# Will this change to a Trainium2 kernel pass its check?

The kernel runs 3 model parts in a row (tinystar, lstm, stablelm) on the 8 cores of one Trainium2 chip. It is written with Tile and Bass and kept as a source tree under src/, which a build step joins into one file. The check builds it, runs it in the instruction-level simulator with the race detector on, and compares the outputs with a reference. The source before the change passes.

## The change

~~~diff
--- a/src/duet.py
+++ b/src/duet.py
@@ -14,7 +14,7 @@
     def drive(self, i, quarters, step=(0, 1)):
         return lambda s: cell.drive(s, self.arena, self.c, self.ls, i, quarters, step)
     def second_drive(self, s):
-        s.pe.wait(s.dve, 2)
+        s.pe.wait(s.dve, s.dve.n)
         self.drive(0, range(4), (1,))(s)
     def by_step(self, n):
         return lambda s: s.give(("inputs", n // 2), s.dve, cell.by_step(s, s.dve, self.ls, n // 2, n % 2))
@@ -41,33 +41,31 @@
         low, high = (0, 1), (2, 3)
         return (
             (self.pump(2), self.second_drive, self.own_inputs(0), self.by_step(2), self.by_step(3), self.drive(1, low), self.turn(1)),
-            (self.pump(2), self.own_inputs(1), self.drive(1, high), self.turn(1)),
-            (self.pump(2), self.project(0), self.first_rows, self.by_step(4), self.by_step(5), self.drive(2, low), self.turn(1)),
-            (self.pump(2), self.own_inputs(2), self.drive(2, high), self.statistics, self.by_step(6), self.by_step(7), self.turn(1)),
-            (self.pump(2), self.own_inputs(3), self.turned, self.drive(3, low), self.turn(1)),
-            (self.pump(2), self.drive(3, high), self.qkv(0)),
-            (self.pump(2), self.qkv(1), self.project(1)),
-            (self.pump(2), self.qkv(2), self.project(2)),
+            (self.pump(2), self.own_inputs(1), self.drive(1, high), self.turn(3)),
+            (self.pump(2), self.project(0), self.first_rows, self.by_step(4), self.turn(3)),
+            (self.pump(2), self.by_step(5), self.own_inputs(2), self.drive(2, low), self.drive(2, high), self.statistics, self.turn(1)),
+            (self.pump(2), self.turned, self.by_step(6), self.turn(3)),
+            (self.pump(2), self.by_step(7), self.own_inputs(3), self.drive(3, low), self.drive(3, high), self.turn(1)),
+            (self.pump(2), self.qkv(0), self.project(1), self.turn(2)),
+            (self.pump(2), self.qkv(1), self.project(2), self.turn(2)),
         )
     def sends(self):
         ls, sl, gather = self.ls, self.sl, self.exchange.gather
         inputs = lambda n: lambda: start.send_inputs(ls, self.exchange, n)
-        tokens = lambda n: lambda: self.outputs.tokens(self.exchange, ls, n)
         rows = lambda i: lambda: self.outputs.rows(self.exchange, ls, i)
-        return ((inputs(4), inputs(5)), (inputs(6), inputs(7)), (lambda: gather(sl.x[:], ls.first[:]),), (tokens(0), tokens(1)),
-                (tokens(2), tokens(3), rows(0)), (tokens(4), tokens(5)), (tokens(6), tokens(7), rows(1)), (rows(2),))
+        return ((inputs(4),), (inputs(5),), (lambda: gather(sl.x[:], ls.first[:]), inputs(6)), (inputs(7),), (rows(0),), (), (rows(1),), (rows(2),))
     def run(self, x, outputs):
         self.outputs = outputs
         lanes, arena, c, ls, sl = self.lanes, self.arena, self.c, self.ls, self.sl
         start.turned(lanes, arena, c, ls, x, self.exchange)
         start.start_state(lanes, arena, c, ls)
-        with Section(lanes, "wait") as s:
-            self.keys.turn(s, 5)
         for n, (pieces, sends) in enumerate(zip(self.pieces(), self.sends())):
-            steps.run(lanes, arena, c, ls, n, self.exchange, pieces, sends)
+            steps.run(lanes, arena, c, ls, n, self.exchange, self.turn(3), pieces, sends)
             if n == 3:
                 norm.power(lanes, c, sl)
+        outputs.tokens(self.exchange, ls)
         with Section(lanes, "last_rows") as s:
+            self.qkv(2)(s)
             self.stream.pump(s, len(self.stream.loads) - self.stream.sent)
             self.keys.turn(s, 32 - self.keys.next)
             self.spread(s)
--- a/src/lstm/steps.py
+++ b/src/lstm/steps.py
@@ -1,14 +1,14 @@
 from src.common.order import Section
 from src.lstm import cell
-def run(lanes, arena, c, p, n, exchange, pieces, after):
+def run(lanes, arena, c, p, n, exchange, wait, pieces, after):
     i, t = divmod(n, 2)
     with Section(lanes, f"step{n}") as s:
         if n == 0:
             state = p.h0t
             first, ready = cell.back(s, arena, p, 0, 0, state)
-            for k in range(2):
-                cell.by_step(s, s.dve, p, 0, k)
-            s.pe.wait(s.dve, 1)
+            wait(s)
+            ready, _ = (cell.by_step(s, s.dve, p, 0, k) for k in range(2))
+            s.pe.wait(s.dve, ready)
             cell.drive(s, arena, c, p, 0, range(4), (0,))
             first = ready = s.pe.n
         else:
--- a/src/outputs.py
+++ b/src/outputs.py
@@ -1,7 +1,6 @@
 from src.common.types import BF16, P
 from src.lstm.config import SEQS, STEPS
 from src.tinystar.config import D
-PARTS = 8
 class Outputs:
     def __init__(self, nc, outs):
         self.nc, self.outs = nc, outs
@@ -9,9 +8,8 @@
         self.y1 = [nc.dram_tensor(f"y1all{i}", [SEQS, 8, 2 * P], BF16, addr_space="Shared") for i in range(STEPS // 2)]
     def buffers(self):
         return [self.y0[:, :, :], *(t[:, :, :] for t in self.y1)]
-    def tokens(self, exchange, ls, n):
-        cols = slice(n * D // PARTS, (n + 1) * D // PARTS)
-        exchange.gather(self.y0[:, :, cols], ls.y0[:, cols])
+    def tokens(self, exchange, ls):
+        exchange.gather(self.y0[:, :, :], ls.y0[:])
     def rows(self, exchange, ls, i):
         exchange.gather(self.y1[i][:, :, :], ls.y1[i][:].rearrange("b t u -> b (t u)"))
     def store(self, n):
--- a/src/schedule.py
+++ b/src/schedule.py
@@ -4,7 +4,7 @@
 from src.common.order import Lanes, Section
 from src.common.stream import Stream
 from src.duet import Duet
-from src.outputs import PARTS, Outputs
+from src.outputs import Outputs
 from src.lstm import load as lstm_load
 from src.lstm.config import STEPS
 from src.lstm.plan import Plan as LstmPlan
@@ -14,7 +14,7 @@
 from src.tinystar import layers as tinystar
 from src.tinystar import load as tinystar_load
 from src.tinystar.plan import Plan as TinystarPlan
-SENDS = 2 + STEPS + STEPS + 1 + PARTS + STEPS // 2 + 2 + 1
+SENDS = 2 + STEPS + STEPS + 1 + 1 + STEPS // 2 + 2 + 1
 def all_loads(ins, c, ts, ls, sl):
     first, second = tinystar_load.loads(ins, ts, 0), tinystar_load.loads(ins, ts, 1)
     halves = stablelm_load.cache(sl.keys, ins["stablelm_k_past"], 2)
~~~

## Review

The diff moves key turns, by_step calls, the qkv pieces and the token sends, and changes the waits in step 0. This first look at src/duet.py asks which method each moved piece calls and which waits each one carries before the change.

~~~text
$ cat -n src/duet.py | sed -n '1,80p'
1	from src.common import norm
2	from src.common.order import Section
3	from src.lstm import cell, project, start, steps
4	from src.stablelm import attend, heads, load, output
5	class Duet:
6	    def __init__(self, lanes, arena, c, ls, sl, keys, stream, exchange):
7	        self.lanes, self.arena, self.c, self.ls, self.sl, self.stream, self.exchange = lanes, arena, c, ls, sl, stream, exchange
8	        self.keys = keys
9	        self.own = [lanes.dma(f"own{i}") for i in range(5)]
10	    def turn(self, n):
11	        return lambda s: self.keys.turn(s, n)
12	    def pump(self, n):
13	        return lambda s: self.stream.pump(s, n)
14	    def drive(self, i, quarters, step=(0, 1)):
15	        return lambda s: cell.drive(s, self.arena, self.c, self.ls, i, quarters, step)
16	    def second_drive(self, s):
17	        s.pe.wait(s.dve, 2)
18	        self.drive(0, range(4), (1,))(s)
19	    def by_step(self, n):
20	        return lambda s: s.give(("inputs", n // 2), s.dve, cell.by_step(s, s.dve, self.ls, n // 2, n % 2))
21	    def own_inputs(self, i):
22	        def piece(s):
23	            s.sp.wait(s.dve, s.dve.n)
24	            project.own_columns(s, self.c, self.ls, i, self.own[i])
25	        return piece
26	    def project(self, i):
27	        return lambda s: project.pair(s, self.arena, self.c, self.ls, i, 7)
28	    def first_rows(self, s):
29	        project.first_rows(s, self.arena, self.c, self.ls, 6)
30	    def statistics(self, s):
31	        heads.statistics(s, self.sl)
32	        load.own_input(s, self.c, self.sl, self.own[4])
33	    def turned(self, s):
34	        heads.turned(s, self.arena, self.c, self.sl)
35	    def qkv(self, part):
36	        return lambda s: heads.project(s, self.arena, self.c, self.sl, part)
37	    def spread(self, s):
38	        n = heads.rotate(s, self.sl)
39	        heads.spread(s, self.arena, self.c, self.sl, n)
40	    def pieces(self):
41	        low, high = (0, 1), (2, 3)
42	        return (
43	            (self.pump(2), self.second_drive, self.own_inputs(0), self.by_step(2), self.by_step(3), self.drive(1, low), self.turn(1)),
44	            (self.pump(2), self.own_inputs(1), self.drive(1, high), self.turn(1)),
45	            (self.pump(2), self.project(0), self.first_rows, self.by_step(4), self.by_step(5), self.drive(2, low), self.turn(1)),
46	            (self.pump(2), self.own_inputs(2), self.drive(2, high), self.statistics, self.by_step(6), self.by_step(7), self.turn(1)),
47	            (self.pump(2), self.own_inputs(3), self.turned, self.drive(3, low), self.turn(1)),
48	            (self.pump(2), self.drive(3, high), self.qkv(0)),
49	            (self.pump(2), self.qkv(1), self.project(1)),
50	            (self.pump(2), self.qkv(2), self.project(2)),
51	        )
52	    def sends(self):
53	        ls, sl, gather = self.ls, self.sl, self.exchange.gather
54	        inputs = lambda n: lambda: start.send_inputs(ls, self.exchange, n)
55	        tokens = lambda n: lambda: self.outputs.tokens(self.exchange, ls, n)
56	        rows = lambda i: lambda: self.outputs.rows(self.exchange, ls, i)
57	        return ((inputs(4), inputs(5)), (inputs(6), inputs(7)), (lambda: gather(sl.x[:], ls.first[:]),), (tokens(0), tokens(1)),
58	                (tokens(2), tokens(3), rows(0)), (tokens(4), tokens(5)), (tokens(6), tokens(7), rows(1)), (rows(2),))
59	    def run(self, x, outputs):
60	        self.outputs = outputs
61	        lanes, arena, c, ls, sl = self.lanes, self.arena, self.c, self.ls, self.sl
62	        start.turned(lanes, arena, c, ls, x, self.exchange)
63	        start.start_state(lanes, arena, c, ls)
64	        with Section(lanes, "wait") as s:
65	            self.keys.turn(s, 5)
66	        for n, (pieces, sends) in enumerate(zip(self.pieces(), self.sends())):
67	            steps.run(lanes, arena, c, ls, n, self.exchange, pieces, sends)
68	            if n == 3:
69	                norm.power(lanes, c, sl)
70	        with Section(lanes, "last_rows") as s:
71	            self.stream.pump(s, len(self.stream.loads) - self.stream.sent)
72	            self.keys.turn(s, 32 - self.keys.next)
73	            self.spread(s)
74	            self.project(3)(s)
75	        outputs.rows(self.exchange, ls, 3)
76	        outputs.store(0)
77	        with Section(lanes, "decode") as s:
78	            d = attend.Decode(s, arena, c, sl)
79	            d.prepare()
80	            for g in range(4):
~~~

src/duet.py shows keys.turn, cell.by_step, cell.drive, project.own_columns and heads.project as the callees, with explicit waits just in second_drive and own_inputs. This look at src/common/order.py asks how give, claim, wait, hand and done are counted and ordered.

~~~text
$ cat -n src/common/order.py | sed -n '1,67p'
1	class Lane:
2	    def __init__(self, engine, sem):
3	        self.engine, self.sem, self.n, self.seen = engine, sem, 0, {}
4	    def mark(self, inst, by=1):
5	        inst.then_inc(self.sem, by)
6	        self.n += by
7	        return self.n
8	    def wait(self, other, n):
9	        if n > self.seen.get(other, 0):
10	            self.engine.wait_ge(other.sem, n)
11	            self.seen[other] = n
12	    def wait_self(self):
13	        self.wait(self, self.n)
14	class Lanes:
15	    def __init__(self, tc):
16	        nc = tc.nc
17	        self.tc, self.nc = tc, nc
18	        self.pe = Lane(nc.tensor, tc.alloc_semaphore("lane_pe"))
19	        self.act = Lane(nc.scalar, tc.alloc_semaphore("lane_act"))
20	        self.dve = Lane(nc.vector, tc.alloc_semaphore("lane_dve"))
21	        self.pool = Lane(nc.gpsimd, tc.alloc_semaphore("lane_pool"))
22	        self.sp = Lane(nc.sync, None)
23	        self.dmas = []
24	    def dma(self, name):
25	        lane = Lane(None, self.tc.alloc_semaphore(name))
26	        self.dmas.append(lane)
27	        return lane
28	class Section:
29	    def __init__(self, lanes, name):
30	        self.lanes, self.name, self.keys, self.credits, self.arrivals = lanes, name, {}, {}, {}
31	        self.ends, self.hands = {}, []
32	        self.pe, self.act, self.dve, self.pool, self.sp = lanes.pe, lanes.act, lanes.dve, lanes.pool, lanes.sp
33	    def _all(self):
34	        return [self.pe, self.act, self.dve, self.pool, self.sp, *self.lanes.dmas]
35	    def __enter__(self):
36	        for lane in self._all():
37	            lane.n, lane.seen = 0, {}
38	        self.guard = self.lanes.tc.tile_critical(name=self.name, done=self.keys)
39	        self.guard.__enter__()
40	        return self
41	    def done(self, lane, *tensors):
42	        self.ends.setdefault(lane, {}).update((t.name, t) for t in tensors)
43	    def hand(self, lane, *tensors, skip=0):
44	        self.hands.append((lane, lane.n + skip, tensors))
45	    def give(self, what, lane, n=None):
46	        self.credits.setdefault(what, []).append((lane, lane.n if n is None else n))
47	    def claim(self, lane, *what):
48	        for one in what:
49	            for other, n in self.credits.pop(one, ()):
50	                lane.wait(other, n)
51	    def arrived(self, lane, tensor):
52	        for dma, n in self.arrivals.get(tensor.name, ()):
53	            lane.wait(dma, n)
54	    def load(self, lane, out, in_, *tensors, engine=None, run=None):
55	        cap = {"max_dma_last_dim": run} if run else {}
56	        n = lane.mark((engine or self.lanes.nc.sync).dma_start(out=out, in_=in_, **cap), 16)
57	        if tensors:
58	            self.done(lane, *tensors)
59	        return n
60	    def __exit__(self, *args):
61	        if args[0] is None:
62	            for lane, n, tensors in self.hands:
63	                self.keys.setdefault((lane.sem, min(n, lane.n)), []).extend(t[:] for t in tensors)
64	            for lane in self._all():
65	                if lane.n:
66	                    self.keys.setdefault((lane.sem, lane.n), []).extend(t[:] for t in self.ends.get(lane, {}).values())
67	        return self.guard.__exit__(*args)
~~~

src/duet.py imports src/stablelm/heads.py, with project called from the moved qkv pieces. This look asks which banks and waits the qkv parts carry, as qkv(2) moves behind the token send.

~~~text
$ cat -n src/stablelm/heads.py | sed -n '1,70p'
1	from src.common import norm
2	from src.common.types import P, Act, Alu, Axis
3	from src.stablelm.config import BATCH, E, EPS, GROUPS, HALF, HEADS, KT, OWN, PER, ROT
4	def halves(p):
5	    x = p.x[:].rearrange("b r n -> b (r n)")
6	    return [x[:, h * 512:(h + 1) * 512] for h in range(2)]
7	def statistics(s, p):
8	    norm.stats(s, halves(p), p, EPS)
9	    s.done(s.dve, p.x)
10	def turned(s, arena, c, p):
11	    ready = [norm.centre(s, p.xn[:, h * 512:(h + 1) * 512], x, p) for h, x in enumerate(halves(p))]
12	    s.done(s.dve, p.mv, p.rstd, p.xn, p.x)
13	    for h, lane in enumerate((s.dve, s.act)):
14	        ps = arena.bank16(6 + h)
15	        n = norm.turn(s, c, 6 + h, ps, [p.xn[:, k * P:(k + 1) * P] for k in range(4 * h, 4 * h + 4)], ready[h])
16	        lane.wait(s.pe, n)
17	        for k in (*range(4 * h, 4 * h + 4), *range(8 + 4 * h, 12 + 4 * h)):
18	            i = k % 4
19	            norm.scale(s, lane, p.ht[:, k, :], ps[:, i * P:(i + 1) * P], p.vec[:, k:k + 1], p.vec[:, KT + k:KT + k + 1])
20	        s.give(6 + h, lane)
21	        s.done(lane, p.ht, p.vec, arena.pairs[3])
22	    s.done(s.pe, p.xn, c.ident, arena.pairs[3])
23	def project(s, arena, c, p, n):
24	    nc = s.lanes.nc
25	    bank, cols = 6 + n % 2, slice(n * OWN, (n + 1) * OWN)
26	    s.claim(s.pe, bank)
27	    ps = arena.bank(bank)[:, 0:OWN]
28	    for k in range(KT):
29	        nc.tensor.matmul(ps, lhsT=p.ht[:, k, :], rhs=p.w[n][:, k, :], start=k == 0, stop=False)
30	    k = s.pe.mark(nc.tensor.matmul(ps, lhsT=c.ones[:, 0:P], rhs=p.bias[:, cols], start=False, stop=True))
31	    lane, do = (s.dve, nc.vector.tensor_copy) if n % 2 else (s.act, nc.scalar.copy)
32	    lane.wait(s.pe, k)
33	    s.give(bank, lane, lane.mark(do(p.qkv[:, cols], ps)))
34	    s.done(s.pe, p.ht, p.w[n], p.bias, c.ones, arena.pairs[3])
35	    s.done(lane, p.qkv, arena.pairs[3])
36	def rotate(s, p):
37	    nc = s.lanes.nc
38	    x = p.qkv[:, 0:2 * OWN].rearrange("p (h t r) -> p h t r", h=2 * HEADS, r=ROT)[:, :, 0:2, :]
39	    a, b = (p.rot[:, i, :].rearrange("p (h t r) -> p h t r", t=2, r=ROT) for i in range(2))
40	    s.dve.mark(nc.vector.tensor_tensor(a, x, p.cs[:, 0:2, :].unsqueeze(1).to_broadcast([P, 2 * HEADS, 2, ROT]), Alu.mult))
41	    for t in range(2):
42	        one = p.cs[:, 2 + t:3 + t, :].to_broadcast([P, 2 * HEADS, ROT])
43	        s.dve.mark(nc.vector.tensor_tensor(b[:, :, t, :], x[:, :, 1 - t, :], one, Alu.mult))
44	    s.dve.wait_self()
45	    n = s.dve.mark(nc.vector.tensor_tensor(x, a, b, Alu.add))
46	    s.dve.wait_self()
47	    q, k = p.qkv[:, 0:OWN], p.qkv[:, OWN:2 * OWN]
48	    s.dve.mark(nc.vector.tensor_tensor(k, q, k, Alu.mult))
49	    s.dve.wait_self()
50	    s.dve.mark(nc.vector.tensor_reduce(p.stat[:, 7, :], k.rearrange("p (h e) -> p h e", e=E), axis=Axis.X, op=Alu.add))
51	    s.act.wait(s.dve, n)
52	    for t in range(2):
53	        n = s.act.mark(nc.scalar.copy(p.qd[:, :, t * E:(t + 1) * E], q.rearrange("p (h e) -> p h e", e=E)))
54	    s.done(s.dve, p.qkv, p.rot, p.cs)
55	    s.done(s.act, p.qkv, p.qd)
56	    return n
57	def regroup(s, p, ps, values, out, picks, rows=slice(0, P)):
58	    nc, n = s.lanes.nc, rows.stop - rows.start
59	    spread = p.conv[:, picks, 0:n].rearrange("p (c j) -> p c j", j=PER)
60	    cols = n // PER
61	    first = rows.start // PER
62	    wide = values[:, first:first + cols].unsqueeze(2).to_broadcast([P, cols, PER])
63	    k = s.dve.mark(nc.vector.tensor_tensor(spread, wide, p.place[:].unsqueeze(1).to_broadcast([P, cols, PER]), Alu.mult))
64	    s.pe.wait(s.dve, k)
65	    k = s.pe.mark(nc.tensor.matmul(ps[rows, 0:GROUPS], lhsT=p.conv[:, picks, 0:n], rhs=p.quarter[:], start=True, stop=True))
66	    s.dve.wait(s.pe, k)
67	    k = s.dve.mark(nc.vector.tensor_copy(out[rows], ps[rows, 0:GROUPS]))
68	    s.done(s.pe, p.conv, p.quarter)
69	    s.done(s.dve, p.conv, p.place, p.stat)
70	    return k
~~~

Section zeroes its counts and credits. Open hazards: last_rows loads over what qkv(2) reads, and spread in qkv(2)'s bank. src/common/stream.py may show: how does pump order a load behind readers?

~~~text
$ cat -n src/common/stream.py | sed -n '1,42p'
1	RING = 10
2	class Load:
3	    def __init__(self, tensor, *copies, run=None):
4	        self.tensor, self.copies, self.names, self.run = tensor, copies, [tensor.name], run
5	    def over(self, *tensors):
6	        self.names += [t.name for t in tensors]
7	        return self
8	class Slots:
9	    def __init__(self, tensors):
10	        self.tensors, self.put, self.got = tensors, 0, 0
11	    def free(self, s, *tensors):
12	        s.hand(s.pe, *tensors)
13	        for t in tensors:
14	            s.give(t.name, s.pe)
15	    def load(self, view):
16	        self.put += 1
17	        t = self.tensors[(self.put - 1) % len(self.tensors)]
18	        return Load(t, (t[:], view))
19	    def halves(self, low, high):
20	        load = self.load(low)
21	        half = load.tensor.shape[0] // 2
22	        return Load(load.tensor, (load.tensor[0:half], low), (load.tensor[half:], high))
23	    def take(self):
24	        self.got += 1
25	        return self.tensors[(self.got - 1) % len(self.tensors)]
26	class Stream:
27	    def __init__(self, lanes):
28	        self.lanes = lanes
29	        self.rings = [lanes.dma(f"ring{i}") for i in range(RING)]
30	        self.loads, self.sent = [], 0
31	    def add(self, loads):
32	        self.loads += loads
33	    def pump(self, s, n=1):
34	        for load in self.loads[self.sent:self.sent + n]:
35	            lane = self.rings[self.sent % RING]
36	            s.sp.wait(lane, lane.n)
37	            s.claim(s.sp, *load.names)
38	            for out, in_ in load.copies:
39	                s.load(lane, out, in_, run=load.run)
40	            s.hand(lane, load.tensor)
41	            s.arrivals.setdefault(load.tensor.name, []).append((lane, lane.n))
42	            self.sent += 1
~~~

The diff names all_loads and SENDS in src/schedule.py, which the lines so far have not shown in full. This look asks in which order the stream loads come.

~~~text
$ cat -n src/schedule.py | sed -n '1,50p'
1	from src.common.arena import Arena
2	from src.common.consts import Consts
3	from src.common.exchange import Exchange
4	from src.common.order import Lanes, Section
5	from src.common.stream import Stream
6	from src.duet import Duet
7	from src.outputs import PARTS, Outputs
8	from src.lstm import load as lstm_load
9	from src.lstm.config import STEPS
10	from src.lstm.plan import Plan as LstmPlan
11	from src.stablelm import load as stablelm_load
12	from src.stablelm.keys import Keys
13	from src.stablelm.plan import Plan as StablelmPlan
14	from src.tinystar import layers as tinystar
15	from src.tinystar import load as tinystar_load
16	from src.tinystar.plan import Plan as TinystarPlan
17	SENDS = 2 + STEPS + STEPS + 1 + PARTS + STEPS // 2 + 2 + 1
18	def all_loads(ins, c, ts, ls, sl):
19	    first, second = tinystar_load.loads(ins, ts, 0), tinystar_load.loads(ins, ts, 1)
20	    halves = stablelm_load.cache(sl.keys, ins["stablelm_k_past"], 2)
21	    keys = [halves[i:i + 2] for i in range(0, len(halves), 2)]
22	    values = stablelm_load.cache(sl.values, ins["stablelm_v_past"], 2)
23	    w_q, w_k, w_v, w_o = stablelm_load.weights(ins, sl)
24	    slots = ts.slots.tensors
25	    w_back, w_in, h0a, h0b, c0, *rest = lstm_load.loads(ins, c, ls)
26	    start = [c0.over(slots[6]), *rest, w_v.over(slots[6]), h0a.over(slots[0]), w_q.over(slots[0]), h0b.over(slots[1]), w_k.over(slots[1])]
27	    wkv, w_q1, w_o1 = second[:3]
28	    return [*first, wkv, *keys[0], w_q1, w_o1, *second[3:9], w_back, w_in, *keys[1], *keys[2], *keys[3], *second[9:], *keys[4], *start,
29	            *(half for pair in keys[5:] for half in pair), *values, w_o]
30	def run(tc, ins, outs):
31	    nc = tc.nc
32	    arena, lanes = Arena(nc), Lanes(tc)
33	    ts, ls, sl = TinystarPlan(arena), LstmPlan(arena), StablelmPlan(arena)
34	    outputs = Outputs(nc, outs)
35	    c = Consts(lanes, arena)
36	    stream = Stream(lanes)
37	    stream.add(all_loads(ins, c, ts, ls, sl))
38	    keys = Keys(lanes, arena, c, sl)
39	    buffers = [*(t[:] for t in (*ts.kvall, *ls.xt, *ls.state, sl.x, *sl.mixall, sl.y2all)), *outputs.buffers()]
40	    vectors = lanes.dma("sl_vectors")
41	    with Exchange(tc, SENDS, buffers) as exchange:
42	        def between():
43	            with Section(lanes, "sl_small") as s:
44	                stablelm_load.small(s, ins, sl, vectors)
45	        def before_last():
46	            with Section(lanes, "sl_columns") as s:
47	                stablelm_load.columns(s, arena, c, sl, 4)
48	        tinystar.run(lanes, arena, c, ts, stream, exchange, ins, between, before_last, keys)
49	        Duet(lanes, arena, c, ls, sl, keys, stream, exchange).run(ts.x, outputs)
50	    nc.sync.dma_start(out=outs[2][:, :], in_=sl.y2all[:].rearrange("b r n -> b (r n)"))
~~~

src/stablelm/heads.py reads p.w and p.bias and writes p.qkv in project, and their placement has not been shown. This look at src/stablelm/plan.py asks where w, keys, qkv and x lie in the arena.

~~~text
$ cat -n src/stablelm/plan.py | sed -n '1,49p'
1	from src.common.types import BF16, F32, P
2	from src.stablelm.config import BATCH, CHUNK, GROUPS, HALF, HEADS, KT, OWN, PER, ROT, RUN
3	KB = 1024
4	VALUES = (("ring", 18 * KB), ("ring", 27 * KB), ("ring", 36 * KB), ("ring", 45 * KB), ("raw", 0), ("ring", 0), ("ring", 54 * KB), ("raw", 8 * KB))
5	class Plan:
6	    def __init__(self, arena):
7	        const = arena.region("const", skip=14 * KB + 512)
8	        self.rows = const.take("sl_rows", [2 * KT, P], BF16)
9	        self.vec = const.take("sl_vec", [P, 2 * KT], F32)
10	        self.bias = const.take("sl_bias", [1, 3 * OWN], BF16)
11	        self.cs16 = const.take("sl_cs16", [P, 4, ROT], BF16)
12	        self.cs = const.take("sl_cs", [P, 4, ROT], F32)
13	        self.stack = const.take("sl_stack", [P, OWN // HEADS], BF16)
14	        self.place = const.take("sl_place", [P, PER], F32)
15	        self.quarter = const.take("sl_quarter", [P, GROUPS], F32)
16	        self.w = [arena.region("ring", skip=skip * KB).take(f"sl_w{n}", [P, KT, OWN], BF16) for n, skip in (("q", 0), ("k", 9), ("v", 54))]
17	        self.w_o = arena.region("ring", skip=9 * KB).take("sl_w_o", [P, KT, OWN], BF16)
18	        keys = arena.region("keys")
19	        self.keys = [keys.take(f"sl_k{i}", [P, CHUNK, RUN], BF16) for i in range(BATCH // CHUNK)]
20	        self.values = [arena.region(name, skip=skip).take(f"sl_v{i}", [P, CHUNK, RUN], BF16) for i, (name, skip) in enumerate(VALUES)]
21	        early = arena.region("act")
22	        self.x = early.take("sl_x", [P, 8, P], BF16)
23	        self.xown = early.take("sl_xown", [P, OWN], BF16)
24	        self.st = early.take("sl_st", [P, 2, 6], F32)
25	        self.mv = early.take("sl_mv", [P, 2], F32)
26	        self.rstd = early.take("sl_rstd", [P, 1], F32)
27	        self.stat = early.take("sl_stat", [P, 8, GROUPS], F32)
28	        early = arena.region("act", skip=3 * KB)
29	        self.qkv = early.take("sl_qkv", [P, 3 * OWN], F32)
30	        self.rot = early.take("sl_rot", [P, 2, 8 * 2 * ROT], F32)
31	        self.qd = early.take("sl_qd", [P, HEADS, P], BF16)
32	        self.qx = early.take("sl_qx", [P, 8, BATCH], BF16)
33	        self.xn = arena.region("act", skip=43904).take("sl_xn", [P, HALF], BF16)
34	        late = arena.region("act", skip=12 * KB)
35	        self.quarters = late.take("sl_quarters", [P, GROUPS, P], F32)
36	        self.turned = late.take("sl_turned", [P, GROUPS, P], F32)
37	        self.back = late.take("sl_back", [P, GROUPS, P], BF16)
38	        self.weights = late.take("sl_weights", [P, GROUPS, P], BF16)
39	        self.px = [late.take(f"sl_px{g}", [P, 2, 8, PER], BF16) for g in range(GROUPS)]
40	        self.y2all = late.take("sl_y2all", [P, 8, OWN], BF16)
41	        self.ht = arena.region("act", skip=26112).take("sl_ht", [P, KT, P], BF16)
42	        late = arena.region("act", skip=26112)
43	        self.m1 = late.take("sl_m1", [P, HEADS, P], BF16)
44	        self.mix32 = late.take("sl_mix32", [P, OWN], F32)
45	        self.mixb = late.take("sl_mixb", [P, OWN], BF16)
46	        self.mixt = [late.take(f"sl_mixt{i}", [P, 2, P // 2], BF16) for i in range(2)]
47	        self.y2 = late.take("sl_y2", [P, OWN], BF16)
48	        self.conv = late.take("sl_conv", [P, 2, P], F32)
49	        self.mixall = [late.take(f"sl_mixall{i}", [P, 8, 2, P // 2], BF16) for i in range(2)]
~~~

The first 70 lines of src/stablelm/heads.py ended with regroup, before spread. This look asks which banks, waits and columns of qkv spread uses in the section that now also holds qkv(2).

~~~text
$ cat -n src/stablelm/heads.py | sed -n '57,93p'
57	def regroup(s, p, ps, values, out, picks, rows=slice(0, P)):
58	    nc, n = s.lanes.nc, rows.stop - rows.start
59	    spread = p.conv[:, picks, 0:n].rearrange("p (c j) -> p c j", j=PER)
60	    cols = n // PER
61	    first = rows.start // PER
62	    wide = values[:, first:first + cols].unsqueeze(2).to_broadcast([P, cols, PER])
63	    k = s.dve.mark(nc.vector.tensor_tensor(spread, wide, p.place[:].unsqueeze(1).to_broadcast([P, cols, PER]), Alu.mult))
64	    s.pe.wait(s.dve, k)
65	    k = s.pe.mark(nc.tensor.matmul(ps[rows, 0:GROUPS], lhsT=p.conv[:, picks, 0:n], rhs=p.quarter[:], start=True, stop=True))
66	    s.dve.wait(s.pe, k)
67	    k = s.dve.mark(nc.vector.tensor_copy(out[rows], ps[rows, 0:GROUPS]))
68	    s.done(s.pe, p.conv, p.quarter)
69	    s.done(s.dve, p.conv, p.place, p.stat)
70	    return k
71	def spread(s, arena, c, p, ready):
72	    nc = s.lanes.nc
73	    n = s.dve.mark(nc.vector.memset(p.qx[:], 0.0))
74	    s.pe.wait(s.act, ready)
75	    for u, (lane, do) in enumerate(((s.dve, nc.vector.tensor_copy), (s.act, nc.scalar.copy))):
76	        ps = arena.bank16(6 + u)
77	        s.claim(s.pe, 6 + u)
78	        for i in range(2):
79	            last = nc.tensor.transpose(ps[:, i * P:(i + 1) * P], p.qd[:, 2 * u + i, :], c.ident[:])
80	        k = s.pe.mark(last)
81	        lane.wait(s.pe, k)
82	        lane.wait(s.dve, n)
83	        src = ps[:, 0:2 * P].rearrange("p (h b) -> p h b", b=BATCH)
84	        out = p.qx[:].rearrange("p (h s) b -> p s h b", s=2)
85	        for t in range(2):
86	            rows = slice(t * E, (t + 1) * E)
87	            lane.mark(do(out[rows, t, 2 * u:2 * u + 2], src[rows]))
88	        s.give(6 + u, lane)
89	        s.done(lane, p.qx, arena.pairs[3])
90	    s.claim(s.pe, 6)
91	    s.dve.wait_self()
92	    s.give(6, s.dve, regroup(s, p, arena.bank(6), p.stat[:, 7, :], p.stat[:, 0, :], 0))
93	    s.done(s.pe, p.qd, c.ident, arena.pairs[3])
~~~

heads.spread reads qd and claims bank 6, so qkv(2)'s bank 6 give is claimed; ring 54 KB holds w_v and a value. Ring places are reused in last_rows by loads whose claims have no matching give from qkv(2). src/stablelm/plan.py sizes its tiles with KT, OWN, CHUNK, RUN, PER and others. This look at src/stablelm/config.py asks their values, so that the ends of w_v, qkv and the value tiles can be worked out.

~~~text
$ cat -n src/stablelm/config.py | sed -n '1,10p'
1	BATCH, D, HEADS, E, PAST = 128, 2048, 4, 64, 128
2	HALF = D // 2
3	KT = D // 128
4	OWN = HEADS * E
5	RUN = 4 * E
6	GROUPS, PER = 4, 32
7	CHUNK = 16
8	ROT = 8
9	EPS = 1e-6
10	SCALE = 0.125
~~~

The position of the stream when Duet starts has not been shown, and it decides which loads remain for the last_rows pump. This grep over the whole of src asks for every pump, keys.turn and turn use with its count.

~~~text
$ grep -rnE 'pump\(|\.turn\(|turn\(s|keys\.|\.sent|Section\(' src
src/duet.py:10:    def turn(self, n):
src/duet.py:11:        return lambda s: self.keys.turn(s, n)
src/duet.py:12:    def pump(self, n):
src/duet.py:13:        return lambda s: self.stream.pump(s, n)
src/duet.py:43:            (self.pump(2), self.second_drive, self.own_inputs(0), self.by_step(2), self.by_step(3), self.drive(1, low), self.turn(1)),
src/duet.py:44:            (self.pump(2), self.own_inputs(1), self.drive(1, high), self.turn(1)),
src/duet.py:45:            (self.pump(2), self.project(0), self.first_rows, self.by_step(4), self.by_step(5), self.drive(2, low), self.turn(1)),
src/duet.py:46:            (self.pump(2), self.own_inputs(2), self.drive(2, high), self.statistics, self.by_step(6), self.by_step(7), self.turn(1)),
src/duet.py:47:            (self.pump(2), self.own_inputs(3), self.turned, self.drive(3, low), self.turn(1)),
src/duet.py:48:            (self.pump(2), self.drive(3, high), self.qkv(0)),
src/duet.py:49:            (self.pump(2), self.qkv(1), self.project(1)),
src/duet.py:50:            (self.pump(2), self.qkv(2), self.project(2)),
src/duet.py:64:        with Section(lanes, "wait") as s:
src/duet.py:65:            self.keys.turn(s, 5)
src/duet.py:70:        with Section(lanes, "last_rows") as s:
src/duet.py:71:            self.stream.pump(s, len(self.stream.loads) - self.stream.sent)
src/duet.py:72:            self.keys.turn(s, 32 - self.keys.next)
src/duet.py:77:        with Section(lanes, "decode") as s:
src/tinystar/start.py:37:    with Section(lanes, "start") as s:
src/tinystar/start.py:39:        stream.pump(s, 2)
src/tinystar/start.py:52:    with Section(lanes, "masks") as s:
src/tinystar/start.py:57:    with Section(lanes, "vectors") as s:
src/tinystar/project.py:12:        n = norm.turn(s, c, 6 + h, ps, [p.xn[:, k::KT] for k in range(3 * h, 3 * h + 3)], ready)
src/tinystar/project.py:55:    with Section(lanes, f"project{l}") as s:
src/tinystar/project.py:57:            cached.turn(s, 3, (s.act,))
src/tinystar/project.py:64:            cached.turn(s, 1)
src/tinystar/ffn.py:46:    with Section(lanes, f"out{l}") as s:
src/tinystar/ffn.py:50:        stream.pump(s, loads[0])
src/tinystar/ffn.py:55:    with Section(lanes, f"ffn{l}") as s:
src/tinystar/ffn.py:57:            cached.turn(s, 3, (s.act,))
src/tinystar/ffn.py:64:        stream.pump(s, loads[1])
src/tinystar/attend.py:64:    def turn(self, g, j):
src/tinystar/attend.py:136:    with Section(lanes, f"attend{l}") as s:
src/tinystar/attend.py:140:        stream.pump(s, loads)
src/tinystar/attend.py:150:                a.turn(g, j)
src/tinystar/out.py:9:    with Section(lanes, "round") as s:
src/schedule.py:43:            with Section(lanes, "sl_small") as s:
src/schedule.py:46:            with Section(lanes, "sl_columns") as s:
src/common/norm.py:17:def turn(s, c, bank, ps, tiles, ready):
src/common/stream.py:30:        self.loads, self.sent = [], 0
(54 lines in all)
~~~

Sizes: KT 16 by OWN 256 by 2 bytes gives 8192 for w_v at ring 54 KB, and CHUNK 16 by RUN 256 by 2 gives 8192 for sl_v6 at the same start. src/tinystar/layers.py may show how many loads each section pumps: is sl_v6 left for last_rows?

~~~text
$ cat -n src/tinystar/layers.py | sed -n '1,17p'
1	from src.tinystar import attend, ffn, project, start
2	from src.tinystar.config import E, LAYERS
3	def run(lanes, arena, c, p, stream, exchange, ins, between, before_last, keys):
4	    gap, vectors = start.run(lanes, arena, c, p, stream, ins)
5	    for l in range(LAYERS):
6	        project.run(lanes, arena, c, p, l, keys)
7	        exchange.gather(p.kvall[l][:], p.kv[:])
8	        if l == 0:
9	            start.later(lanes, arena, c, p, ins, gap, vectors)
10	        attend.run(lanes, arena, c, p, l, stream, (7, 14)[l])
11	        if l == 0:
12	            start.second_vectors(lanes, arena, c, p)
13	            lanes.nc.gpsimd.memset(p.qt[E:E + 1, :, :], 0.0)
14	            between()
15	        else:
16	            before_last()
17	        ffn.run(lanes, arena, c, p, l, keys, stream, ((1, 6), (1, 12))[l])
~~~

Pumps 2, 7, 1, 6, 14, 1 and 12 give 43 before Duet. The load list of src/schedule.py starts with the loads of tinystar's first layer and spreads those of the second among other loads; the lengths of both have not been shown. This look at src/tinystar/load.py asks how many loads each layer adds, to fix the place of sl_v6 in the stream.

~~~text
$ cat -n src/tinystar/load.py | sed -n '1,45p'
1	import concourse.bass as bass
2	from src.common.stream import Load
3	from src.common.types import P, Alu
4	from src.tinystar.config import B_A, B_KV, B_M, B_Q, B_UP, D, E, G_A, G_M, HEADS, KT, SCALE
5	def first(s, ins, c, p, lane):
6	    view = ins["tinystar_x"].rearrange("(i c) d -> i c d", c=8)[:, bass.ds(c.pid, 1), :]
7	    return s.load(lane, p.xn[:], view.rearrange("i c d -> i (c d)"), p.xn)
8	def key_value_weights(ins, p, l):
9	    view = lambda name: ins[name][l, :, :].rearrange("(p k) n -> p k n", k=KT)
10	    return Load(p.wkv[l], (p.wkv[l][:, :, 0:E], view("tinystar_w_k")), (p.wkv[l][:, :, E:P], view("tinystar_w_v")))
11	def vectors(s, ins, p, l, lane):
12	    load = lambda out, in_: s.load(lane, out, in_, engine=None if l else s.lanes.nc.scalar)
13	    for at, name in ((G_A, "g_a"), (B_A, "b_a"), (G_M, "g_m"), (B_M, "b_m")):
14	        load(p.vec16[l][:, at:at + KT], ins["tinystar_" + name][l, :].rearrange("(p k) -> p k", k=KT))
15	    load(p.vec16[l][:, B_UP:B_Q].rearrange("p (b k) -> p b k", k=KT), ins["tinystar_b_up"][l, :].rearrange("(b p k) -> p b k", p=P, k=KT))
16	    heads = ins["tinystar_b_q"][l, :].rearrange("(h e) -> h e", e=E)
17	    for h, name in enumerate(("b_k", "b_v")):
18	        cols = slice(h * E, (h + 1) * E)
19	        load(p.vrows[l][0:HEADS, cols], heads)
20	        load(p.vrows[l][HEADS:HEADS + 1, cols], ins["tinystar_" + name][l:l + 1, :])
21	    for h, name in enumerate(("b_o", "b_down")):
22	        load(p.rows[l][0:1, h * D:(h + 1) * D], ins["tinystar_" + name][l:l + 1, :])
23	    s.done(lane, p.vrows[l], p.rows[l], p.vec16[l])
24	def vector_columns(s, arena, c, p, l, bank, lane):
25	    nc = s.lanes.nc
26	    n = HEADS + 1
27	    ps = arena.bank16(bank)[:, 0:n]
28	    s.pe.wait(lane, lane.n)
29	    k = s.pe.mark(nc.tensor.transpose(ps, p.vrows[l][:], c.ident[0:n, 0:n]))
30	    s.done(s.pe, p.vrows[l])
31	    s.dve.wait(lane, lane.n)
32	    s.dve.mark(nc.vector.tensor_copy(p.vec[l][:, 0:B_Q], p.vec16[l][:]))
33	    s.dve.wait(s.pe, k)
34	    s.dve.mark(nc.vector.tensor_scalar(p.vec[l][:, B_Q:B_KV], ps[:, 0:HEADS], SCALE, None, Alu.mult))
35	    s.dve.mark(nc.vector.tensor_copy(p.vec[l][:, B_KV:B_KV + 1], ps[:, HEADS:n]))
36	    s.done(s.dve, p.vec[l], p.vec16[l])
37	def blocks(ins, p, l):
38	    view = lambda name: ins[name][l, :, :].rearrange("(p k) n -> p k n", k=KT)
39	    up = view("tinystar_w_up")
40	    down = ins["tinystar_w_down"][l, :, :].rearrange("(b p k) n -> b p k n", p=P, k=KT)
41	    w_o = ins["tinystar_w_o"][l, :, :].rearrange("(u k e) n -> u e k n", u=2, e=E)
42	    loads = [p.slots.load(view("tinystar_w_q")), p.slots.halves(w_o[0], w_o[1])]
43	    return loads + [p.slots.load(up[:, :, b * D:(b + 1) * D]) for b in range(4)] + [p.slots.load(down[b]) for b in range(4)]
44	def loads(ins, p, l):
45	    return [key_value_weights(ins, p, l), *blocks(ins, p, l)]
~~~

The stream lines show a claim by tensor name as the load's wait for readers, so sl_v6 waits on no qkv reader in the section. src/schedule.py unpacks lstm_load.loads into five names and a rest of unknown length. This look at src/lstm/load.py asks that length, to end the count of loads ahead of sl_v6.

~~~text
$ cat -n src/lstm/load.py | sed -n '1,18p'
1	import concourse.bass as bass
2	from src.common.stream import Load
3	from src.common.types import P
4	from src.lstm.config import GATES, HID
5	def gate_columns(pid, w, src):
6	    view = src.rearrange("(k p) (g c u) -> p g c k u", p=P, g=4, c=8)
7	    return Load(w, *((w[:, :, q * P:(q + 1) * P], view[:, g, bass.ds(pid, 1), :, :].rearrange("p c k u -> p (c k) u")) for q, g in enumerate(GATES)))
8	def own(pid, view):
9	    return view[:, bass.ds(pid, 1)]
10	def loads(ins, c, p):
11	    bias = ins["lstm_b_in"].rearrange("(o g c u) -> o g c u", o=1, g=4, c=8)
12	    b_in = Load(p.b_in, *((p.b_in[:, q * P:(q + 1) * P], bias[:, g, bass.ds(c.pid, 1), :].rearrange("o c u -> o (c u)")) for q, g in enumerate(GATES)))
13	    c0 = own(c.pid, ins["lstm_c0"].rearrange("b (c u) -> b c u", c=8)).rearrange("b c u -> b (c u)")
14	    b_row = own(c.pid, ins["lstm_b_o"].rearrange("(o c n) -> o c n", o=1, c=8)).rearrange("o c n -> o (c n)")
15	    w_own = own(c.pid, ins["lstm_w_o"].rearrange("(k p) (c u) -> p c k u", p=P, c=8)).rearrange("p c k u -> p (c k) u")
16	    h0 = [Load(t, (t[:], ins["lstm_h0"][:, i * HID // 2:(i + 1) * HID // 2])) for i, t in enumerate(p.h0)]
17	    return [gate_columns(c.pid, p.w_back, ins["lstm_w_back"]), gate_columns(c.pid, p.w_in, ins["lstm_w_in"]), *h0, Load(p.c0, (p.c0[:], c0)),
18	            Load(p.b_row, (p.b_row[:], b_row)), b_in, Load(p.w_own, (p.w_own[:], w_own))]
~~~

The list has w_own, b_in and b_row as the rest, so 43 loads precede Duet, 16 go in its steps and 7 remain. The order of qkv(2)'s w_v reads against the sl_v6 load is missing; the label between a race and a bad read stays open. Question: does the check report a data race on those bytes?

## Verdict

1. The change moves qkv(2) from step7 into last_rows, adds key turns and delays by_step, input and token sends.
2. Placement: sl_wv and sl_v6 both start at ring 54 KB (stablelm/plan.py 4, 16) and fill 16*256*2 = 8192 bytes per partition.
3. Stream: pumps 2+7+1+6+14+1+12 = 43 load everything ahead of the keys[5:] halves. Eight steps send 16: 6 key halves and 10 value halves, sl_v0 to sl_v4. sl_v5, sl_v6, sl_v7 and w_o remain for last_rows.
4. Before: qkv(2) ended in step7, a section ahead of the load.
5. Now: reader and load share one section. pump (stream.py 36-37) waits for its ring lane and claims sl_v6; heads.project gives just its bank. SP has no wait for PE, so the write of sl_v6 is unordered with the matmuls on sl_wv. This weighs most and fires.
6. Closed: spread claims bank 6, which qkv(2) gives. SENDS falls by 7, as do the gathers.
7. Open: a report as a bad read instead of a race.

Forecast: data race.

## The check

~~~text
tile_stack_tinystar_lstm_stablelm.py: 33 modules, 1512 lines
E   concourse.bass_interp.WorkerRaceCondition: Worker process crashed during simulation: 1 (exit code 1), 2 (exit code 1), 4 (exit code 1), 5 (exit code 1), 6 (exit code 1), 7 (exit code 1)
E   Worker 1 raised bass_rust.RaceCondition: Single-core race (core 0)
E   WRITE(timed_kernel/sl_v6_205) without proper synchronization with prior op READ(timed_kernel/sl_wv_189) which is PE instruction #1611, but this WRITE is only synchronized with PE instructions through #1536. The current op is SDMA packets on HWDGE queue of SP (qSPDynamicHW) engines 0,1,2,3,4,5,6,7,8,9,10,11,12,13,14,15 (#105 on engine 0).
E   Prior Instruction I-3173 :  PE Matmult wait:S[lane_pe]>=249 out=[dt.float32@banks67_set:[[1024, 128], [1, 256]]] in=[dt.bfloat16@timed_kernel/sl_wv_189_set:[[4096, 128], [1, 256]], dt.bfloat16@timed_kernel/sl_ht_227_set:[[2048, 128], [1, 128]]] start_tensor_calc=True stop_tensor_calc=False tile_size=(128, 128) tile_position=(0, 0)  layer=timed_kernel
E   Current Instruction I-3194 :  SP DMACopy wait:S[ring1]>=112 out=[dt.bfloat16@timed_kernel/sl_v6_205_set:[[4096, 128], [256, 8], [1, 256]]] in=[dt.bfloat16@stablelm_v_past_set+3145728:[[256, 128], [32768, 8], [1, 256]]] queue=qSPDynamicHW mode=Copy oob_is_err=True cce_op=AluOpType.bypass single_packet=False ant_dge_precooked=True  update:S[ring1]+=16 layer=timed_kernel
E   Prior READ AP: PhysicalAccessPattern(ap=[[4096, 128], [1, 256]], offset=0, dtype=dt.bfloat16, dynamic_ap_info=None, memref='timed_kernel/sl_wv_189', memsetref='timed_kernel/sl_wv_189_set', shape_register=None, bass_ap=None)
E   Current WRITE AP: PhysicalAccessPattern(ap=[[4096, 128], [256, 8], [1, 256]], offset=0, dtype=dt.bfloat16, dynamic_ap_info=None, memref='timed_kernel/sl_v6_205', memsetref='timed_kernel/sl_v6_205_set', shape_register=None, bass_ap=None)
E   Shadow view of prior READ:1799
E   Shadow view of current WRITE:1809
E   Prior Instruction Traceback:
E     File "test_sim_stack_tinystar_lstm_stablelm.py", line 1161, in test_tile_stack_tinystar_lstm_stablelm
E       _rtest()
E     File "test_sim_stack_tinystar_lstm_stablelm.py", line 867, in test_tile_stack_tinystar_lstm_stablelm
E       _ret = tile_stack_tinystar_lstm_stablelm_kernel(tc, ins, outs)
E     File "src/main.py:9, in tile_stack_tinystar_lstm_stablelm_kernel
E       schedule__run(tc, ins, outs)
E     File "src/schedule.py:49, in schedule__run
E       duet__Duet(lanes, arena, c, ls, sl, keys, stream, exchange).run(ts.x, outputs)
E     File "src/duet.py:68, in run
E       self.qkv(2)(s)
E     File "src/duet.py:36, in <lambda>
E       return lambda s: stablelm_heads__project(s, self.arena, self.c, self.sl, part)
E     File "src/stablelm/heads.py:29, in stablelm_heads__project
E       nc.tensor.matmul(ps, lhsT=p.ht[:, k, :], rhs=p.w[n][:, k, :], start=k == 0, stop=False)
E   Current Instruction Traceback:
E     File "test_sim_stack_tinystar_lstm_stablelm.py", line 1161, in test_tile_stack_tinystar_lstm_stablelm
E       _rtest()
E     File "test_sim_stack_tinystar_lstm_stablelm.py", line 867, in test_tile_stack_tinystar_lstm_stablelm
E       _ret = tile_stack_tinystar_lstm_stablelm_kernel(tc, ins, outs)
E     File "src/main.py:9, in tile_stack_tinystar_lstm_stablelm_kernel
E       schedule__run(tc, ins, outs)
E     File "src/schedule.py:49, in schedule__run
E       duet__Duet(lanes, arena, c, ls, sl, keys, stream, exchange).run(ts.x, outputs)
E     File "src/duet.py:69, in run
E       self.stream.pump(s, len(self.stream.loads) - self.stream.sent)
E     File "src/common/stream.py:39, in pump
E       s.load(lane, out, in_, run=load.run)
E     File "src/common/order.py:56, in load
E       n = lane.mark((engine or self.lanes.nc.sync).dma_start(out=out, in_=in_, **cap), 16)
E   caused by RuntimeError: in instruction I-3194: OpDebugInfo(OpDebugInfoData { op_name: None, tensorizer_id: None, filename: Some("tile_stack_tinystar_lstm_stablelm.py"), lineno: Some(105), bass_funcname: Some("common_order__Section.load"), kernel_name: Some("test_tile_stack_tinystar_lstm_stablelm:timed_kernel"), 
E   (The other workers' errors are in this exception's `raised`, and on stderr.)
1 failed
~~~

## Finding the cause

The check answered yes: it reports a RaceCondition for the write of sl_v6 against the PE read of sl_wv, from src/duet.py lines 69 and 68. This patch lets two loads go first and makes SP wait for qkv(2) ahead of the rest. Does the detector accept that order, and do the outputs still match?

The message names the SP copy into sl_v6 (pump, src/duet.py line 69) as unordered with the PE matmul that reads sl_wv (qkv(2), line 68, through heads.py line 29). src/stablelm/plan.py puts both tensors at ring 54 KB. Before the change qkv(2) stood in step7, and Tile ordered the aliases at the section's edge. The change put it into last_rows, the section whose pump issues sl_v6. Instructions of one section body get no waits against each other from Tile, and pump claims the name sl_v6, for which heads.project gives nothing. 43 + 16 loads are sent before last_rows; the two halves of sl_v5 come next and lie over sl_wq, last read in step6, then both halves of sl_v6. A wait of SP for PE after qkv(2) and ahead of the sl_v6 pair would order the reuse.

~~~diff
--- a/src/duet.py
+++ b/src/duet.py
@@ -65,7 +65,9 @@
                 norm.power(lanes, c, sl)
         outputs.tokens(self.exchange, ls)
         with Section(lanes, "last_rows") as s:
+            self.stream.pump(s, 2)
             self.qkv(2)(s)
+            s.sp.wait(s.pe, s.pe.n)
             self.stream.pump(s, len(self.stream.loads) - self.stream.sent)
             self.keys.turn(s, 32 - self.keys.next)
             self.spread(s)
~~~

The check likely passes: SP issues both halves of sl_v5, waits for the PE mark at the end of qkv(2), then issues sl_v6 and the rest. PE needs none of those loads for qkv(2), so no deadlock is expected. The remaining risk is a second hazard hidden behind the first race.

~~~text
tile_stack_tinystar_lstm_stablelm.py: 33 modules, 1514 lines
Relative error of output 0 in the simulator: 4.693e-03
Relative error of output 1 in the simulator: 4.977e-03
Relative error of output 2 in the simulator: 6.113e-03
1 passed
~~~

The fix was run again with one part left out at a time (lines of the changed kernel):
- src/duet.py:68: not needed, the check passes without it.
- src/duet.py:69: needed, the last part left.

What is left of the fix, which passes:

~~~diff
--- a/src/duet.py
+++ b/src/duet.py
@@ -66,6 +66,7 @@
         outputs.tokens(self.exchange, ls)
         with Section(lanes, "last_rows") as s:
             self.qkv(2)(s)
+            s.sp.wait(s.pe, s.pe.n)
             self.stream.pump(s, len(self.stream.loads) - self.stream.sent)
             self.keys.turn(s, 32 - self.keys.next)
             self.spread(s)
~~~

## Why

src/stablelm/plan.py places sl_wv and sl_v6 at ring offset 54 KB, 8192 bytes per partition each. The change moved qkv(2), whose PE matmuls read sl_wv, from step7 into last_rows, where the pump on the next line loads sl_v6 through SP's queue. The pump claims the name sl_v6, for which heads.project gives nothing, so SP had no wait for those matmuls. The check raised RaceCondition for the write of sl_v6 against the read of sl_wv. With s.sp.wait(s.pe, s.pe.n) between the two lines the check passed; the first fix's additional pump(2) proved unneeded.

To carry away: the read of sl_wv and the load of sl_v6 over it held in separate sections, or in one section with SP waiting for PE's count between them, and raced in one section without that wait.

Read before the verdict: src/duet.py:1-80, src/common/order.py:1-67, src/stablelm/heads.py:1-70, src/common/stream.py:1-42, src/schedule.py:1-50, src/stablelm/plan.py:1-49, src/stablelm/heads.py:57-93, src/stablelm/config.py:1-10, src/tinystar/layers.py:1-17, src/tinystar/load.py:1-45, src/lstm/load.py:1-18.
